# Will this change to a Trainium2 kernel pass its check?

The kernel runs 3 model parts in a row (lintf, moonenc, read2) on the 8 cores of one Trainium2 chip. It is written with Tile and Bass and kept as a source tree under src/, which a build step joins into one file. The check builds it, runs it in the instruction-level simulator with the race detector on, and compares the outputs with a reference. The source before the change passes.

## The change

~~~diff
--- a/src/lintf/merge.py
+++ b/src/lintf/merge.py
@@ -14,9 +14,10 @@
         mm.chain(pe, banks.bank(K.pairs, n)[:96, :], [(K.c.ident1[:], L.xo[:, 512 * n : 512 * n + 512])], stop=False)
 def columns(K):
     pe, act, c = K.pe, K.act, K.c
+    pe.wait_ge(K.vec, 2)
     for n in ("l.b_mup", "m.g_a0", "m.g_m0", "m.g_a1", "m.g_m1"):
         pe.wait_ge(K.ring[N[n] % RING], 16 * (N[n] // RING + 1))
-    up, gains = banks.half(K.pairs, 2)[:, :8], banks.half(K.pairs, 3)[: MC.KP, :16]
+    up, gains = banks.half(K.pairs, 6)[:, :8], banks.half(K.pairs, 7)[: MC.KP, :16]
     vectors.turn(pe, c, up, C.VEC_UP, 1, 512, 4)
     vectors.turn(pe, c, gains, MC.VEC, 4, MC.D, MC.KB).then_inc(K.vec, 1)
     act.wait_ge(K.vec, 3)
--- a/src/lintf/mix.py
+++ b/src/lintf/mix.py
@@ -1,17 +1,18 @@
 from src.common import banks, exchange, mm
 from src.common.names import AF, OP, P
 from src.lintf.project import DONE, V
-PE = {"scores": (1, 5), "k": (3, 7), "states": (4, 9), "out": (8, 10), "turned": (11, 12)}
+PE = {"k": (1, 6), "scores": (2, 7), "states": (4, 9), "out": (5, 10), "turned": (11, 12)}
 AC = {"k": (1, 4), "states": (3, 6), "turned": (7, 8)}
 TURNED_K = (range(3), range(3, 5))
 SLOTS = (range(3), range(3, 5))
-SCORES, OUT, TURNED = ((4, 6), (4, 5)), (2, 6), (3, 7)
+KTURN, SCORES, OUT, TURNED = (2, 0), ((3, 0), (4, 5)), (2, 6), (3, 7)
 def turned_k(K, g):
     pe, act, L, M = K.pe, K.act, K.l, K.lm
     tiles = TURNED_K[g]
-    out = banks.half(K.pairs, 0)
-    pe.wait_ge(M.dv1, DONE[g]["k"])
-    pe.wait_ge(*((M.ac2, AC["k"][0]) if g else (M.ac1, 18)))
+    out = banks.half(K.pairs, KTURN[g])
+    pe.wait_ge(M.dv1, DONE[1]["k"] if g else 27)
+    if g:
+        pe.wait_ge(M.dv2, 2)
     mm.turn(pe, K.c.ident, [(out[:, n * P : (n + 1) * P], L.kT[:, c * P : (c + 1) * P]) for n, c in enumerate(tiles)]).then_inc(M.pe2, 1)
     act.wait_ge(M.pe2, PE["k"][g])
     dst = L.ktok[:, tiles[0] : tiles[-1] + 1, :].rearrange("p c e -> p (c e)")
@@ -19,7 +20,8 @@
 def scores(K, g):
     pe, L, M = K.pe, K.l, K.lm
     pe.wait_ge(M.dv1, DONE[g]["q"])
-    pe.wait_ge(*((M.dv2, 2) if g else (M.ac1, V[0])))
+    if g == 0:
+        pe.wait_ge(M.ac1, 16)
     for i in range(3):
         tok = slice((3 * g + i) * P, (3 * g + i + 1) * P)
         for h in range(2):
@@ -40,8 +42,7 @@
     act.wait_ge(K.made, 11)
     pe.wait_ge(M.ac2, AC["k"][g])
     pe.wait_ge(M.ac1, V[g])
-    if g:
-        pe.wait_ge(M.ac2, AC["states"][0])
+    pe.wait_ge(*((M.ac2, AC["states"][0]) if g else (M.ac1, 18)))
     acc = banks.bank(K.pairs, 1)
     for s in slots:
         out = acc[:, (s - slots[0]) * 130 : (s - slots[0] + 1) * 130]
@@ -56,8 +57,6 @@
     pe, L, M = K.pe, K.l, K.lm
     pe.wait_ge(M.dv2, 2 * g + 2)
     pe.wait_ge(M.ac1, V[g])
-    if g == 0:
-        pe.wait_ge(K.vec, 5)
     for i in range(3 * g, 3 * g + 3):
         tok = slice(i * P, (i + 1) * P)
         out = banks.bank(K.pairs, OUT[g])[:, (i % 3) * 130 : (i % 3 + 1) * 130]
--- a/src/lintf/program.py
+++ b/src/lintf/program.py
@@ -16,46 +16,46 @@
     norm1.rows(K)
     norm1.turns(K, 0)
     norm1.columns(K)
-    spin(7, 3)
     norm1.turns(K, 1)
-    spin(7, 1)
+    merge.columns(K)
     norm1.turns(K, 2)
-    spin(7, 2)
+    spin(4, 2)
     norm1.out(K, 0, K.act, range(8))
     project.sums(K, 0, "kqv")
     project.elu_act(K, 0)
     project.elu_dve(K, 0, "k")
     for i in range(3, 6):
         norm1.turns(K, i)
-    spin(7, 2)
+    spin(7, 3)
     norm1.out(K, 1, K.dve, range(4, 8))
     norm1.out(K, 1, K.act, range(4))
     project.v_out(K, 0)
     project.elu_dve(K, 0, "q")
-    project.sums(K, 1, "kq")
-    mix.scores(K, 0)
+    def between():
+        mix.turned_k(K, 0)
+        mix.scores(K, 0)
+    project.sums(K, 1, "kq", between)
     for h in range(2):
         mix.masked(K, 0, h)
-    mix.turned_k(K, 0)
+    mix.states(K, 0)
     project.elu_act(K, 1)
     project.sums(K, 1, "v")
-    mix.states(K, 0)
     project.v_out(K, 1)
-    project.elu_dve(K, 1, "k")
-    project.elu_dve(K, 1, "q")
-    merge.columns(K)
+    mix.outputs(K, 0)
+    for s in "kq":
+        project.elu_dve(K, 1, s)
+    mix.turned_k(K, 1)
     mix.scores(K, 1)
     for h in range(2):
         mix.masked(K, 1, h)
-    mix.turned_k(K, 1)
-    mix.outputs(K, 0)
     mix.states(K, 1)
     mix.divided(K, 0)
-    spin(3, 1)
+    spin(2, 1)
     mix.outputs(K, 1)
     mix.divided(K, 1)
     mix.turned(K, 0)
     merge.residual(K)
+    spin(5, 2)
     mix.turned(K, 1)
     mix.send(K)
 def run(K):
--- a/src/lintf/project.py
+++ b/src/lintf/project.py
@@ -21,7 +21,7 @@
             for n in ("b_" + s, "w" + s):
                 pe.wait_ge(K.ring[N["l." + n] % RING], 16 * (N["l." + n] // RING + 1))
     else:
-        pe.wait_ge(M.dv2 if "v" in names else M.dv1, 2 if "v" in names else DONE[0]["k"])
+        pe.wait_ge(M.ac1 if "v" in names else M.dv1, V[0] if "v" in names else DONE[0]["k"])
     for s in names:
         bias = K.c.rows[row, BIAS[s] : BIAS[s] + P]
         out = acc[s].rearrange("p (i t) -> p i t", i=3)
--- a/src/order.py
+++ b/src/order.py
@@ -1,7 +1,10 @@
+EARLY = ("l.g_a", "l.b_a", "l.g_m", "l.b_m", "l.b_mup", "m.g_a0", "m.g_m0", "m.g_a1", "m.g_m1")
+FIRST = (
+    "l.x0", "l.x1", "l.x2", "l.x3", "l.b_k", "l.b_q", "l.b_v", "l.wk", "l.wq", "l.x4", "l.wv", "l.x5",
+    "l.b_o", "l.wo0", "l.wo1", "l.wu0", "l.wu1", "l.wd", "l.b_mdown", "m.b_dn",
+)
 OWN = ("l.xo", "m.cos", "m.sin")
 REST = (
-    "l.x0", "l.x1", "l.x2", "l.g_a", "l.b_a", "l.g_m", "l.b_m", "l.b_k", "l.b_q", "l.b_v", "l.wk", "l.wq", "l.x3", "l.wv", "l.x4", "l.x5",
-    "l.b_mup", "m.g_a0", "m.g_m0", "m.g_a1", "m.g_m1", "l.b_o", "l.b_mdown", "m.b_dn", "l.wo0", "l.wo1", "l.wu0", "l.wu1", "l.wd",
     ("lm", "land_mix", 16), ("lm", "out_mix", 16), "m.up0", "m.b_up0",
     ("lm", "land_h3", 16), ("lm", "out_h", 64), "r.tab0", "m.wq0", "m.wk0", "m.wv0",
     ("lm", "land_p3", 16), ("lm", "out_p", 64), "m.wo0", "r.tab1",
@@ -10,6 +13,5 @@
     ("mm", "land_qkv1", 16), ("mm", "out_qkv1", 32), "m.dn1", "r.g_m", "r.g_out", "r.tab3",
     ("mm", "land_mix1", 16), ("mm", "out_mix1", 16), "r.tab4", "r.gate", "r.up", "r.tab5", "r.wd",
 )
-_NAMES = [x for x in REST if isinstance(x, str)]
-N = {name: n for n, name in enumerate(_NAMES[:16] + list(OWN) + _NAMES[16:])}
+N = {name: n for n, name in enumerate(EARLY + FIRST + OWN + tuple(x for x in REST if isinstance(x, str)))}
 
--- a/src/schedule.py
+++ b/src/schedule.py
@@ -28,11 +28,12 @@
     K.ins = {n: {k[len(n) + 1 :]: v for k, v in ins.items() if k.startswith(n + "_")} for n in ("lintf", "moonenc", "read2")}
     return K
 def weights(K):
-    pid = K.act.partition_id()
-    own = lintf_loads.own(K.l, K.ins["lintf"], pid) | moonenc_loads.own(K.c, K.ins["moonenc"], pid)
-    stream.run(K.act, K, order.OWN, order.N, own)
     loads = lintf_loads.loads(K.l, K.c, K.ins["lintf"]) | moonenc_loads.loads(K.m, K.c, K.ins["moonenc"]) | read2_loads.loads(K.r, K.ins["read2"])
-    stream.run(K.sp, K, order.REST, order.N, loads)
+    stream.run(K.act, K, order.EARLY, order.N, loads)
+    stream.run(K.sp, K, order.FIRST, order.N, loads)
+    pid = K.sp.partition_id()
+    loads |= lintf_loads.own(K.l, K.ins["lintf"], pid) | moonenc_loads.own(K.c, K.ins["moonenc"], pid)
+    stream.run(K.sp, K, order.OWN + order.REST, order.N, loads)
 def spread_results(K, y0, y1):
     K.pool.wait_ge(K.rm.land_h2, 16)
     exchange.gather(K.pool, y0[:, :, :], K.l.y[:], K.rm.land_y0, K.rm.sent, "R p f -> S R p f")
~~~

## Review

The diff reorders the mixing phase and moves PSUM halves for the key turns, scores and columns. This look reads lines 1 to 80 of src/lintf/mix.py, which the diff's hunks name: which bank does each step write, and which semaphore counts does each step wait for and raise?

~~~text
$ cat -n src/lintf/mix.py | sed -n '1,80p'
1	from src.common import banks, exchange, mm
2	from src.common.names import AF, OP, P
3	from src.lintf.project import DONE, V
4	PE = {"scores": (1, 5), "k": (3, 7), "states": (4, 9), "out": (8, 10), "turned": (11, 12)}
5	AC = {"k": (1, 4), "states": (3, 6), "turned": (7, 8)}
6	TURNED_K = (range(3), range(3, 5))
7	SLOTS = (range(3), range(3, 5))
8	SCORES, OUT, TURNED = ((4, 6), (4, 5)), (2, 6), (3, 7)
9	def turned_k(K, g):
10	    pe, act, L, M = K.pe, K.act, K.l, K.lm
11	    tiles = TURNED_K[g]
12	    out = banks.half(K.pairs, 0)
13	    pe.wait_ge(M.dv1, DONE[g]["k"])
14	    pe.wait_ge(*((M.ac2, AC["k"][0]) if g else (M.ac1, 18)))
15	    mm.turn(pe, K.c.ident, [(out[:, n * P : (n + 1) * P], L.kT[:, c * P : (c + 1) * P]) for n, c in enumerate(tiles)]).then_inc(M.pe2, 1)
16	    act.wait_ge(M.pe2, PE["k"][g])
17	    dst = L.ktok[:, tiles[0] : tiles[-1] + 1, :].rearrange("p c e -> p (c e)")
18	    act.activation(dst, out[:, : len(tiles) * P], AF.Copy).then_inc(M.ac2, 1)
19	def scores(K, g):
20	    pe, L, M = K.pe, K.l, K.lm
21	    pe.wait_ge(M.dv1, DONE[g]["q"])
22	    pe.wait_ge(*((M.dv2, 2) if g else (M.ac1, V[0])))
23	    for i in range(3):
24	        tok = slice((3 * g + i) * P, (3 * g + i + 1) * P)
25	        for h in range(2):
26	            rows = slice(64 * h, 64 * h + 64)
27	            out = banks.bank(K.pairs, SCORES[g][h])[:, i * P : (i + 1) * P]
28	            m = pe.matmul(out, L.kT[rows, tok], L.qT[rows, tok], start=True, stop=True, skip_group_check=True)
29	            if i == 2:
30	                m.then_inc(M.pe2, 1)
31	def masked(K, g, h):
32	    dve, L, M = K.dve, K.l, K.lm
33	    dve.wait_ge(M.pe2, PE["scores"][g] + h)
34	    src = banks.bank(K.pairs, SCORES[g][h])[:, : 3 * P].rearrange("p (i t) -> p i t", t=P)
35	    mask = K.c.mask[:].unsqueeze(1).to_broadcast([P, 3, P])
36	    dve.tensor_tensor(L.A[:, h, 3 * g : 3 * g + 3, :], src, mask, OP.mult).then_inc(M.dv2, 1)
37	def states(K, g):
38	    pe, act, L, M = K.pe, K.act, K.l, K.lm
39	    slots = SLOTS[g]
40	    act.wait_ge(K.made, 11)
41	    pe.wait_ge(M.ac2, AC["k"][g])
42	    pe.wait_ge(M.ac1, V[g])
43	    if g:
44	        pe.wait_ge(M.ac2, AC["states"][0])
45	    acc = banks.bank(K.pairs, 1)
46	    for s in slots:
47	        out = acc[:, (s - slots[0]) * 130 : (s - slots[0] + 1) * 130]
48	        last = mm.chain(pe, out, [(L.ktok[:, c, :], L.va[:, c].rearrange("p h e -> p (h e)")) for c in range(s + 1)])
49	    last.then_inc(M.pe2, 1)
50	    act.wait_ge(M.pe2, PE["states"][g])
51	    src = acc[:, : len(slots) * 130].rearrange("p (s e) -> p s e", e=130)
52	    for h in range(2):
53	        rows, cols = slice(64 * h, 64 * h + 64), slice(65 * h, 65 * h + 65)
54	        act.activation(L.state[rows, slots[0] : slots[-1] + 1, cols], src[rows, :, cols], AF.Copy).then_inc(M.ac2, 1)
55	def outputs(K, g):
56	    pe, L, M = K.pe, K.l, K.lm
57	    pe.wait_ge(M.dv2, 2 * g + 2)
58	    pe.wait_ge(M.ac1, V[g])
59	    if g == 0:
60	        pe.wait_ge(K.vec, 5)
61	    for i in range(3 * g, 3 * g + 3):
62	        tok = slice(i * P, (i + 1) * P)
63	        out = banks.bank(K.pairs, OUT[g])[:, (i % 3) * 130 : (i % 3 + 1) * 130]
64	        for h in range(2):
65	            last = mm.chain(pe, out[:, 65 * h : 65 * h + 65], [(L.A[:, h, i, :], L.va[:, i, h, :])], start=h == 0, stop=i == 0)
66	        if i in (1, 4):
67	            pe.wait_ge(M.ac2, AC["states"][g])
68	        if i:
69	            last = mm.chain(pe, out, [(L.qT[:, tok], L.state[:, i - 1, :])], start=False)
70	    last.then_inc(M.pe2, 1)
71	def divided(K, g):
72	    dve, L, M = K.dve, K.l, K.lm
73	    dve.wait_ge(M.pe2, PE["out"][g])
74	    tiles = slice(3 * g, 3 * g + 3)
75	    out = banks.bank(K.pairs, OUT[g])[:, :390].rearrange("p (i h e) -> p i h e", i=3, h=2)
76	    den = L.den[:, tiles, :]
77	    dve.tensor_scalar(den, out[:, :, :, 64], 1e-6, None, OP.add).then_inc(M.dv2, 1)
78	    dve.wait_ge(M.dv2, 3 * g + 5)
79	    dve.reciprocal(den, den).then_inc(M.dv2, 1)
80	    dve.wait_ge(M.dv2, 3 * g + 6)
~~~

The step lines show turned_k writing half 0, scores banks 4 and 6 or 4 and 5, states bank 1, outputs banks 2 and 6, with counts on pe2, ac2, dv2. Line 3 imports DONE and V from src/lintf/project.py, which the diff also edits. Which PSUM halves do the projection sums hold, which engines read them, and what do dv1 27, ac1 16 and ac1 18 stand for?

~~~text
$ cat -n src/lintf/project.py | sed -n '1,80p'
1	from src.common import banks
2	from src.common.names import AF, OP, P
3	from src.common.stream import RING
4	from src.lintf import config as C
5	from src.order import N
6	BANKS = ({"q": 4, "k": 5, "v": 6}, {"q": 7, "k": 5, "v": 6})
7	SUMS = ({"k": 4, "q": 5, "v": 6}, {"k": 10, "q": 11, "v": 12})
8	RELU = ({"k": 11, "q": 12}, {"k": 20, "q": 21})
9	DONE = ({"k": 25, "q": 30}, {"k": 31, "q": 32})
10	V = (19, 24)
11	BIAS = {"q": 0, "k": P, "v": 2 * P}
12	ORDER = (range(8), (4, 0, 5, 1, 6, 2, 7, 3))
13	def sums(K, g, names, meanwhile=None):
14	    pe, L, M = K.pe, K.l, K.lm
15	    row = slice(C.ROW_QK, C.ROW_QK + 1)
16	    ones = K.c.ones[row, :].unsqueeze(1).to_broadcast([1, 3, P])
17	    acc = {s: banks.bank(K.pairs, BANKS[g][s])[:, : C.HALF] for s in names}
18	    if g == 0:
19	        pe.wait_ge(K.vec, 2)
20	        for s in names:
21	            for n in ("b_" + s, "w" + s):
22	                pe.wait_ge(K.ring[N["l." + n] % RING], 16 * (N["l." + n] // RING + 1))
23	    else:
24	        pe.wait_ge(M.dv2 if "v" in names else M.dv1, 2 if "v" in names else DONE[0]["k"])
25	    for s in names:
26	        bias = K.c.rows[row, BIAS[s] : BIAS[s] + P]
27	        out = acc[s].rearrange("p (i t) -> p i t", i=3)
28	        left, right = (K.c.ones[row, :], bias.unsqueeze(1).to_broadcast([1, 3, P])) if s == "v" else (bias, ones)
29	        pe.matmul(out, left, right, start=True, stop=False, skip_group_check=True)
30	    for n, j in enumerate(ORDER[g]):
31	        if n == 4 and meanwhile:
32	            meanwhile()
33	        if g == 0:
34	            pe.wait_ge(M.ac1, 3 + j)
35	        elif "k" in names:
36	            pe.wait_ge(M.ac1 if j < 4 else M.dv1, 15 + j if j < 4 else 22 + j)
37	        stop = n == 7
38	        for s in names:
39	            w = {"q": L.wq, "k": L.wk, "v": L.wv}[s][:, j, :]
40	            if s != "v":
41	                last = pe.matmul(acc[s], w, L.hT[:, j, g * C.HALF : (g + 1) * C.HALF], start=False, stop=stop, skip_group_check=True)
42	            else:
43	                for i in range(3):
44	                    tokens = L.hT[:, j, g * C.HALF + i * P : g * C.HALF + (i + 1) * P]
45	                    last = pe.matmul(acc[s][:, i * P : (i + 1) * P], tokens, w, start=False, stop=stop, skip_group_check=True)
46	            if stop:
47	                last.then_inc(M.pe1, 1)
48	def elu_act(K, g):
49	    act, L, M = K.act, K.l, K.lm
50	    for s in "kq":
51	        act.wait_ge(M.pe1, SUMS[g][s])
52	        if g == 1:
53	            act.wait_ge(M.dv1, DONE[0][s])
54	        src = banks.bank(K.pairs, BANKS[g][s])[:, : C.HALF]
55	        act.activation(L.e[:, "qk".index(s), :], src, AF.Relu, scale=-1.0).then_inc(M.ac1, 1)
56	    for s in "kq":
57	        e = L.e[:, "qk".index(s), :]
58	        act.wait_ge(M.ac1, RELU[g][s])
59	        act.activation(e, e, AF.Exp, scale=-1.0).then_inc(M.ac1, 1)
60	def elu_dve(K, g, s):
61	    dve, L, M = K.dve, K.l, K.lm
62	    out = (L.qT if s == "q" else L.kT)[:, g * C.HALF : (g + 1) * C.HALF]
63	    src = banks.bank(K.pairs, BANKS[g][s])[:, : C.HALF]
64	    dve.wait_ge(M.ac1, RELU[g][s] + 2)
65	    dve.scalar_tensor_tensor(out, src, 1.0, L.e[:, "qk".index(s), :], OP.add, OP.max).then_inc(M.dv1, 1)
66	def v_out(K, g):
67	    act, L, M = K.act, K.l, K.lm
68	    act.wait_ge(M.pe1, SUMS[g]["v"])
69	    act.wait_ge(K.made, 11)
70	    src = banks.bank(K.pairs, BANKS[g]["v"])[:, : C.HALF].rearrange("p (i h e) -> p i h e", i=3, h=2)
71	    act.activation(L.va[:, 3 * g : 3 * g + 3, :, 0:64], src, AF.Copy).then_inc(M.ac1, 1)
~~~

The mix.py lines show that the bank numbers pass through banks.bank and banks.half, imported at line 1 from src/common. The diff moves columns to halves 6 and 7 and mixes half and bank indices. Which PSUM bytes does each number denote, and do half n and bank n name the same bank?

~~~text
$ cat -n src/common/banks.py | sed -n '1,40p'
1	from src.common.names import BF, F32, P
2	def place(nc):
3	    return [nc.alloc_psum_tensor(f"pair{k}", [P, 2, 512], F32) for k in range(4)]
4	def bank(pairs, k):
5	    return pairs[k // 2][:, k % 2, :]
6	def half(pairs, k):
7	    return pairs[k // 2][:, k % 2, :].bitcast(BF)
~~~

The mix.py lines show K.vec 5 guarding outputs of group 0, a wait that the diff removes while moving columns earlier. This look opens src/lintf/merge.py from its hunk: which K.vec counts does columns raise, which engine reads its two halves, and which later steps wait for the results?

~~~text
$ cat -n src/lintf/merge.py | sed -n '1,60p'
1	from src.common import banks, exchange, mm, norm, vectors
2	from src.common.names import AF, OP
3	from src.common.stream import RING
4	from src.lintf import config as C
5	from src.lintf import mix
6	from src.moonenc import config as MC
7	from src.order import N
8	def residual(K):
9	    pe, L = K.pe, K.l
10	    pe.wait_ge(K.lm.ac2, mix.AC["states"][1])
11	    for n in ("xo", "b_o"):
12	        pe.wait_ge(K.ring[N["l." + n] % RING], 16 * (N["l." + n] // RING + 1))
13	    for n in range(2):
14	        mm.chain(pe, banks.bank(K.pairs, n)[:96, :], [(K.c.ident1[:], L.xo[:, 512 * n : 512 * n + 512])], stop=False)
15	def columns(K):
16	    pe, act, c = K.pe, K.act, K.c
17	    for n in ("l.b_mup", "m.g_a0", "m.g_m0", "m.g_a1", "m.g_m1"):
18	        pe.wait_ge(K.ring[N[n] % RING], 16 * (N[n] // RING + 1))
19	    up, gains = banks.half(K.pairs, 2)[:, :8], banks.half(K.pairs, 3)[: MC.KP, :16]
20	    vectors.turn(pe, c, up, C.VEC_UP, 1, 512, 4)
21	    vectors.turn(pe, c, gains, MC.VEC, 4, MC.D, MC.KB).then_inc(K.vec, 1)
22	    act.wait_ge(K.vec, 3)
23	    vectors.out(act, c.cols[:, C.B_UP : C.B_UP + 4], up, 1, 4).then_inc(K.vec, 1)
24	    vectors.out(act, c.cols[: MC.KP, MC.GAIN : MC.GAIN + 16], gains, 4, MC.KB).then_inc(K.vec, 1)
25	def sums(K):
26	    pe, L, M = K.pe, K.l, K.lm
27	    pe.wait_ge(M.land_mix, 16)
28	    for n in ("wo0", "wo1"):
29	        pe.wait_ge(K.ring[N["l." + n] % RING], 16 * (N["l." + n] // RING + 1))
30	    for n in range(2):
31	        at = slice(512 * n, 512 * n + 512)
32	        mm.chain(pe, banks.bank(K.pairs, n)[:96, :], [(L.mixA[:, r, :], L.wo[:, r, at]) for r in range(8)], start=False).then_inc(M.pe3, 1)
33	def normed(K):
34	    dve, act, pool, L, M = K.dve, K.act, K.pool, K.l, K.lm
35	    half = [banks.bank(K.pairs, n)[:96, :] for n in range(2)]
36	    st, mv, rstd, nmr = L.st[:96, 0], L.mv[:96, 0], L.rstd[:96, 0:1], L.nmr[:96, 0:1]
37	    for n in range(2):
38	        dve.wait_ge(M.pe3, 1 + n)
39	        last = norm.moments(dve, st[:, n : n + 1], half[n], 512)
40	    last.then_inc(M.dv3, 1)
41	    dve.wait_ge(M.dv3, 1)
42	    dve.bn_aggr(mv, st).then_inc(M.dv3, 1)
43	    dve.wait_ge(M.dv3, 2)
44	    dve.tensor_scalar(mv[:, 1:2], mv[:, 1:2], C.EPS, None, OP.add).then_inc(M.dv3, 1)
45	    pool.wait_ge(M.dv3, 3)
46	    norm.inverse(pool, rstd, mv[:, 1:2], K.c.half[:96]).then_inc(M.po3, 1)
47	    dve.wait_ge(M.po3, 1)
48	    norm.minus(dve, nmr, mv[:, 0:1], rstd).then_inc(M.dv3, 1)
49	    norm.center(dve, L.xh2[:, :512], half[0], mv[:, 0:1], rstd).then_inc(M.dv3, 1)
50	    act.wait_ge(M.dv3, 4)
51	    norm.center_act(act, L.xh2[:, 512:], half[1], nmr, rstd).then_inc(M.ac3, 1)
52	def turned(K):
53	    pe, act, dve, L, M, c = K.pe, K.act, K.dve, K.l, K.lm, K.c.cols
54	    pe.wait_ge(M.dv3, 5)
55	    pe.wait_ge(M.ac3, 1)
56	    x = L.xh2[:].rearrange("p (c j) -> p j c", j=8)
57	    for n, blocks in enumerate((range(5), range(5, 8))):
58	        out = banks.half(K.pairs, 2 + n)
59	        mm.turn(pe, K.c.ident, [(out[:, (j % 5) * 96 : (j % 5 + 1) * 96], x[:, j, :]) for j in blocks]).then_inc(M.pe3, 1)
60	    dve.wait_ge(M.pe3, 3)
~~~

The mix.py lines show waits on ac1 and dv1, which other steps of the program raise. The diff reorders src/lintf/program.py and passes a function between to project.sums. In which order do the steps stand before the change, and what does spin do?

~~~text
$ cat -n src/lintf/program.py | sed -n '1,75p'
1	from src.common import banks, exchange, warm
2	from src.common.names import AF
3	from src.lintf import merge, mix, mlp, norm1, project
4	from src.moonenc import program as moonenc
5	from src.moonenc.project import tables
6	from src.read2 import fill
7	from src.read2.config import WINDOWS
8	def start(K):
9	    K.c.make(K.pool, K.made)
10	    K.pool.memset(K.l.va[:], 1.0).then_inc(K.made, 1)
11	    K.pool.memset(K.l.state[:], 0.0).then_inc(K.made, 1)
12	    exchange.credit(K.pool, K.lm.ready, K.lm.out_ready)
13	    K.c.picker(K.nc, K.made)
14	    K.pe.wait_ge(K.made, 3)
15	def heads(K, spin):
16	    norm1.rows(K)
17	    norm1.turns(K, 0)
18	    norm1.columns(K)
19	    spin(7, 3)
20	    norm1.turns(K, 1)
21	    spin(7, 1)
22	    norm1.turns(K, 2)
23	    spin(7, 2)
24	    norm1.out(K, 0, K.act, range(8))
25	    project.sums(K, 0, "kqv")
26	    project.elu_act(K, 0)
27	    project.elu_dve(K, 0, "k")
28	    for i in range(3, 6):
29	        norm1.turns(K, i)
30	    spin(7, 2)
31	    norm1.out(K, 1, K.dve, range(4, 8))
32	    norm1.out(K, 1, K.act, range(4))
33	    project.v_out(K, 0)
34	    project.elu_dve(K, 0, "q")
35	    project.sums(K, 1, "kq")
36	    mix.scores(K, 0)
37	    for h in range(2):
38	        mix.masked(K, 0, h)
39	    mix.turned_k(K, 0)
40	    project.elu_act(K, 1)
41	    project.sums(K, 1, "v")
42	    mix.states(K, 0)
43	    project.v_out(K, 1)
44	    project.elu_dve(K, 1, "k")
45	    project.elu_dve(K, 1, "q")
46	    merge.columns(K)
47	    mix.scores(K, 1)
48	    for h in range(2):
49	        mix.masked(K, 1, h)
50	    mix.turned_k(K, 1)
51	    mix.outputs(K, 0)
52	    mix.states(K, 1)
53	    mix.divided(K, 0)
54	    spin(3, 1)
55	    mix.outputs(K, 1)
56	    mix.divided(K, 1)
57	    mix.turned(K, 0)
58	    merge.residual(K)
59	    mix.turned(K, 1)
60	    mix.send(K)
61	def run(K):
62	    def spin(bank, count):
63	        warm.spin(K.pe, K.c.ident, banks.bank(K.pairs, bank), count)
64	    start(K)
65	    spin(4, 15)
66	    heads(K, spin)
67	    spin(5, 12)
68	    merge.sums(K)
69	    spin(5, 10)
70	    merge.normed(K)
71	    merge.turned(K)
72	    merge.spread(K)
73	    tables(K)
74	    moonenc.prepare(K)
75	    K.act.preload_act_table(AF.Gelu_apprx_tanh)
~~~

banks.py answered that half n and bank n share one PSUM bank. program.py and project.py showed the order, and merge.py line 22 waits for vec 3. Hazards: columns' halves 6 and 7 against norm1.turns and spin; scores in bank 3; half 2 turns against norm1; FIRST and EARLY ring counts; vec counts. Which banks, and which of ac1, dv1 and pe1, does norm1 use?

~~~text
$ cat -n src/lintf/norm1.py | sed -n '1,80p'
1	from src.common import banks, mm, norm, vectors
2	from src.common.names import AF, OP
3	from src.common.stream import RING
4	from src.lintf import config as C
5	from src.order import N
6	def columns(K):
7	    pe, act, c = K.pe, K.act, K.c
8	    for n in ("g_a", "b_a", "g_m", "b_m"):
9	        pe.wait_ge(K.ring[N["l." + n] % RING], 16 * (N["l." + n] // RING + 1))
10	    psum = banks.half(K.pairs, 5)
11	    vectors.turn(pe, c, psum, C.VEC, 4, C.D, 8).then_inc(K.vec, 1)
12	    act.wait_ge(K.vec, 1)
13	    vectors.out(act, c.cols[:, :32], psum, 4, 8).then_inc(K.vec, 1)
14	def stats(K, i):
15	    dve, L, M, n = K.dve, K.l, K.lm, N[f"l.x{i}"]
16	    dve.wait_ge(K.ring[n % RING], 16 * (n // RING + 1))
17	    norm.moments(dve, L.st[:, i % 2], L.x[:, i, :], C.D).then_inc(M.dv1, 1)
18	def rows(K):
19	    dve, pool, act, L, M = K.dve, K.pool, K.act, K.l, K.lm
20	    stats(K, 0)
21	    for i in range(C.TILES):
22	        mv, mean, var, rstd = L.mv[:, i], L.mv[:, i, 0:1], L.mv[:, i, 1:2], L.rstd[:, i : i + 1]
23	        dve.wait_ge(M.dv1, max(4 * i, 1))
24	        dve.bn_aggr(mv, L.st[:, i % 2]).then_inc(M.dv1, 1)
25	        dve.wait_ge(M.dv1, 4 * i + 2)
26	        dve.tensor_scalar(var, var, C.EPS, None, OP.add).then_inc(M.dv1, 1)
27	        pool.wait_ge(M.dv1, 4 * i + 3)
28	        norm.inverse(pool, rstd, var, K.c.half[:]).then_inc(M.po1, 1)
29	        if i < 5:
30	            stats(K, i + 1)
31	        dve.wait_ge(M.po1, i + 1)
32	        if i < 2:
33	            norm.minus(dve, L.nmr[:, i : i + 1], mean, rstd).then_inc(M.dv1, 1)
34	            act.wait_ge(M.dv1, 4 * i + 5)
35	            norm.center_act(act, L.xh[:, i, :], L.x[:, i, :], L.nmr[:, i : i + 1], rstd).then_inc(M.ac1, 1)
36	        else:
37	            if i > 2:
38	                dve.wait_ge(M.pe1, i - 2)
39	            norm.center(dve, L.xh[:, i % 3, :], L.x[:, i, :], mean, rstd).then_inc(M.dv1, 1)
40	def turns(K, i):
41	    pe, L, M = K.pe, K.l, K.lm
42	    pe.wait_ge(M.ac1 if i < 2 else M.dv1, i + 1 if i < 2 else min(4 * i + 5, 24))
43	    x = L.xh[:, i % 3, :].rearrange("p (c j) -> p j c", j=8)
44	    for b in range(4):
45	        if i == 3:
46	            pe.wait_ge(M.ac1, 2 * b + 4)
47	        out = banks.half(K.pairs, b)[:, :768].rearrange("p (j i c) -> p j i c", j=2, i=3)
48	        last = mm.turn(pe, K.c.ident, [(out[:, j, i % 3, :], x[:, 2 * b + j, :]) for j in range(2)])
49	    last.then_inc(M.pe1, 1)
50	def out(K, g, engine, blocks):
51	    c, L, M = K.c.cols, K.l, K.lm
52	    engine.wait_ge(K.vec, 2)
53	    engine.wait_ge(M.pe1, 3 if g == 0 else 9)
54	    for j in blocks:
55	        src = banks.half(K.pairs, j // 2)[:, (j % 2) * C.HALF : (j % 2 + 1) * C.HALF]
56	        dst, gain, bias = L.hT[:, j, g * C.HALF : (g + 1) * C.HALF], c[:, C.G_A[j] : C.G_A[j] + 1], c[:, C.B_A[j] : C.B_A[j] + 1]
57	        if engine is K.act:
58	            engine.activation(dst, src, AF.Identity, scale=gain, bias=bias).then_inc(M.ac1, 1)
59	        else:
60	            engine.tensor_scalar(dst, src, gain, bias, OP.mult, OP.add).then_inc(M.dv1, 1)
~~~

norm1.out(K, 1) reads halves 0 to 3, with ac1 15 to 18 and dv1 26 to 29. Bank 6 is open: project.py line 29 writes its v bias after vec 2, while merge.py line 23 reads half 6 and raises vec to 4. The ring counts from project.py line 3 are open too. How are RING and the loads in stream ordered, and where else is vec used?

~~~text
$ grep -rnE 'RING|K\.vec\b|K\.ring|ring\[|def run\(|wait_ge\(.*ring|then_inc\(.*ring|stream\.run|\.vec =' src
src/schedule.py:23:    K.pairs, K.ring, K.c = banks.place(nc), stream.ring(tc), Consts(nc)
src/schedule.py:24:    K.made, K.vec, K.end, K.end2, K.gone, K.gone2 = (tc.alloc_semaphore(n) for n in ("made", "vec", "end", "end2", "gone", "gone2"))
src/schedule.py:33:    stream.run(K.act, K, order.OWN, order.N, own)
src/schedule.py:35:    stream.run(K.sp, K, order.REST, order.N, loads)
src/schedule.py:54:def run(tc, ins, outs):
src/common/stream.py:1:RING = 16
src/common/stream.py:3:    return [tc.alloc_semaphore(f"load{k}") for k in range(RING)]
src/common/stream.py:4:def run(queue, K, names, numbers, loads):
src/common/stream.py:11:        if n >= RING:
src/common/stream.py:12:            queue.wait_ge(K.ring[n % RING], 16 * (n // RING))
src/common/stream.py:13:        queue.dma_start(*loads[name]).then_inc(K.ring[n % RING], 16)
src/common/consts.py:13:        self.vec = z.put("vec", [P, 1024], BF)
src/moonenc/mlp.py:3:from src.common.stream import RING
src/moonenc/mlp.py:9:    K.pe.wait_ge(K.ring[n % RING], 16 * (n // RING + 1))
src/moonenc/project.py:3:from src.common.stream import RING
src/moonenc/project.py:10:        pool.wait_ge(K.ring[N["m." + n] % RING], 16 * (N["m." + n] // RING + 1))
src/moonenc/project.py:23:        pe.wait_ge(K.ring[load % RING], 16 * (load // RING + 1))
src/moonenc/attend.py:80:def run(K, l):
src/moonenc/program.py:13:def run(K):
src/read2/readout.py:98:def run(K):
src/read2/mlp.py:3:from src.common.stream import RING
src/read2/mlp.py:8:    engine.wait_ge(K.ring[n % RING], 16 * (n // RING + 1))
src/read2/fill.py:3:from src.common.stream import RING
src/read2/fill.py:22:        pe.wait_ge(K.ring[load % RING], 16 * (load // RING + 1))
src/lintf/norm1.py:3:from src.common.stream import RING
src/lintf/norm1.py:9:        pe.wait_ge(K.ring[N["l." + n] % RING], 16 * (N["l." + n] // RING + 1))
src/lintf/norm1.py:11:    vectors.turn(pe, c, psum, C.VEC, 4, C.D, 8).then_inc(K.vec, 1)
src/lintf/norm1.py:12:    act.wait_ge(K.vec, 1)
src/lintf/norm1.py:13:    vectors.out(act, c.cols[:, :32], psum, 4, 8).then_inc(K.vec, 1)
src/lintf/norm1.py:16:    dve.wait_ge(K.ring[n % RING], 16 * (n // RING + 1))
src/lintf/norm1.py:52:    engine.wait_ge(K.vec, 2)
src/lintf/mix.py:60:        pe.wait_ge(K.vec, 5)
src/lintf/mlp.py:3:from src.common.stream import RING
src/lintf/mlp.py:12:            pe.wait_ge(K.ring[load % RING], 16 * (load // RING + 1))
src/lintf/mlp.py:24:        act.wait_ge(K.vec, 5)
src/lintf/mlp.py:33:        pe.wait_ge(K.ring[N["l.wd"] % RING], 16 * (N["l.wd"] // RING + 1))
src/lintf/mlp.py:56:    pe.wait_ge(K.ring[N["l.b_mdown"] % RING], 16 * (N["l.b_mdown"] // RING + 1))
src/lintf/project.py:3:from src.common.stream import RING
src/lintf/project.py:19:        pe.wait_ge(K.vec, 2)
src/lintf/project.py:22:                pe.wait_ge(K.ring[N["l." + n] % RING], 16 * (N["l." + n] // RING + 1))
(49 lines in all)
~~~

stream.py lines 11 to 13 showed that each load from number 16 on waits for its ring predecessor; the vec waits are norm1.py 12 and 52, mix.py 60, mlp.py 24 and project.py 19, besides cut-off lines. The bank 6 hazard turns on vectors, which merge.py calls at lines 20 and 23. Which bytes does vectors.out read, and on which engine instruction does its vec increment sit?

~~~text
$ cat -n src/common/vectors.py | sed -n '1,40p'
1	from src.common.names import AF
2	def turn(pe, c, psum, at, n, width, blocks):
3	    src = c.vec[at : at + n, :width].rearrange("v (p j) -> v j p", j=blocks)
4	    step = n + n % 2
5	    for j in range(blocks):
6	        out = psum[: width // blocks, j * step : j * step + n]
7	        last = pe.transpose(out, src[:, j, :], c.ident[at : at + n, at : at + n])
8	    return last
9	def out(act, cols, psum, n, blocks):
10	    step = n + n % 2
11	    src = psum[:, : blocks * step].rearrange("p (j v) -> p j v", v=step)[:, :, :n]
12	    return act.activation(cols.rearrange("p (j v) -> p j v", v=n), src, AF.Copy)
~~~

vectors.out reads columns from 0 of half 6 with one act activation, which carries the vec increment. project.py line 29 starts at the same first byte of bank 6, since banks.py line 7 only bitcasts the bank. Does the race detector judge such a pair by semaphore order or by simulated time, and does it cover PSUM?

~~~text
$ grep -rnE 'race_detect|RaceDetect|vector clock|happens.before|data race|[Rr]ace condition' lib/concourse
(library or docs, not printed)
~~~

The names in race_detector.pyi, at lines 75 and 112, suggest clocks kept per sender; those lines did not state the rule or PSUM coverage. A further hazard from the program.py hunk: spin(2, 1) follows divided(0), which reads bank 2 on dve. Which columns of the bank given to it does warm.spin write, and does it wait?

~~~text
$ grep -rnE '^' src/common/warm.py
1:from src.common.names import P
2:def spin(pe, ident, bank, count):
3:    out = bank.rearrange("p (n c) -> p n c", c=P)
4:    rhs = ident[:].unsqueeze(1).to_broadcast([P, 4, P])
5:    for _ in range(count):
6:        pe.matmul(out, ident[:], rhs, start=True, stop=True)
~~~

warm.py showed that spin writes the full bank and has no wait, so spin(2, 1) against divided(0) on bank 2 is a second open hazard beside half 6. The race_detector.pyi hit at line 112 is the class itself. Does its text order accesses by semaphores rather than by simulated time, and does it track PSUM?

~~~text
$ cat -n lib/concourse/race_detector.pyi | sed -n '110,185p'
(library or docs, not printed)
~~~

Lines 110 to 185 of the stub list methods for an engine's clock and for semaphore updates; they do not mention PSUM, so its coverage stays likely. Still open from the diff is the queue hazard in src/schedule.py: act issues EARLY, then sp issues FIRST, OWN and REST. Where does weights stand relative to the kernel's steps, and what stands ahead on act and sp?

~~~text
$ cat -n src/schedule.py | sed -n '18,75p'
18	from src.read2.plan import Marks as Read2Marks
19	from src.read2.plan import Plan as Read2Plan
20	def setup(tc, ins):
21	    nc = tc.nc
22	    K = SimpleNamespace(tc=tc, nc=nc, pe=nc.tensor, act=nc.scalar, dve=nc.vector, pool=nc.gpsimd, sp=nc.sync)
23	    K.pairs, K.ring, K.c = banks.place(nc), stream.ring(tc), Consts(nc)
24	    K.made, K.vec, K.end, K.end2, K.gone, K.gone2 = (tc.alloc_semaphore(n) for n in ("made", "vec", "end", "end2", "gone", "gone2"))
25	    K.l, K.lm = LintfPlan(nc), LintfMarks(tc)
26	    K.m, K.mm = MoonencPlan(nc, K.l.y), MoonencMarks(tc)
27	    K.r, K.rm = Read2Plan(nc, K.m.y), Read2Marks(tc)
28	    K.ins = {n: {k[len(n) + 1 :]: v for k, v in ins.items() if k.startswith(n + "_")} for n in ("lintf", "moonenc", "read2")}
29	    return K
30	def weights(K):
31	    pid = K.act.partition_id()
32	    own = lintf_loads.own(K.l, K.ins["lintf"], pid) | moonenc_loads.own(K.c, K.ins["moonenc"], pid)
33	    stream.run(K.act, K, order.OWN, order.N, own)
34	    loads = lintf_loads.loads(K.l, K.c, K.ins["lintf"]) | moonenc_loads.loads(K.m, K.c, K.ins["moonenc"]) | read2_loads.loads(K.r, K.ins["read2"])
35	    stream.run(K.sp, K, order.REST, order.N, loads)
36	def spread_results(K, y0, y1):
37	    K.pool.wait_ge(K.rm.land_h2, 16)
38	    exchange.gather(K.pool, y0[:, :, :], K.l.y[:], K.rm.land_y0, K.rm.sent, "R p f -> S R p f")
39	    exchange.gather(K.pool, y1[:, :, :], K.m.y[:], K.rm.land_y1, K.rm.sent, "R p f -> S R p f")
40	    K.sp.wait_ge(K.rm.land_y0, 16)
41	    K.sp.wait_ge(K.rm.land_y1, 16)
42	    K.sp.sem_inc(K.gone, 1)
43	def placed(K):
44	    own = [getattr(K.r, n) for n in K.r.READOUT]
45	    found = []
46	    for plan in (K.c, K.l, K.m, K.r):
47	        for v in vars(plan).values():
48	            found += v if isinstance(v, list) else list(v.values()) if isinstance(v, dict) else [v]
49	    found = [t for t in found if hasattr(t, "alloc_name") and all(t is not o for o in own)]
50	    both = [K.c.ident, K.r.h2A, K.r.rmsA, K.r.tab, K.r.tabT, K.r.tab4, *K.pairs]
51	    results = [K.l.y, K.m.y]
52	    layers = [t[:] for t in found + K.pairs if all(t is not y for y in results)]
53	    return layers, [t[:] for t in results], [t[:] for t in own + both if t is not K.r.finA]
54	def run(tc, ins, outs):
55	    K = setup(tc, ins)
56	    nc = tc.nc
57	    y = [nc.dram_tensor(f"y{n}_all", [8, 96, width], BF) for n, width in ((0, 1024), (1, 416))]
58	    layers, results, readout_only = placed(K)
59	    with tc.tile_critical(name="layers", done={(K.end, 1): layers, (K.gone, 1): [t[:, :, :] for t in y] + results}):
60	        K.act.preload_act_table(AF.Exp)
61	        weights(K)
62	        lintf.run(K)
63	        moonenc.run(K)
64	        read2.enter(K)
65	        fill.wait_all(K, K.pool, len(FILL))
66	        K.pool.sem_inc(K.end, 1)
67	        spread_results(K, *y)
68	    for n in range(2):
69	        nc.sync.dma_start(outs[n].rearrange("(i s r) c -> s i r c", s=8, r=16), y[n][:, :, :].rearrange("s (i r) c -> s i r c", r=16))
70	    tc.no_sync_barrier()
71	    with tc.tile_critical(name="readout", done={(K.end2, 1): readout_only, (K.gone2, 1): [K.r.finA[:]]}):
72	        read2.leave(K)
73	        K.sp.wait_ge(K.rm.land_fin, 16)
74	        K.sp.sem_inc(K.gone2, 1)
75	        for n, sends in (("qkv0", 2), ("qkv1", 2), ("mix0", 1), ("mix1", 1)):
~~~

schedule.py answered the queue question: weights stands ahead of lintf.run inside one tile_critical block; EARLY is numbered 0 to 8, below RING 16. Two PSUM pairs remain unordered on the lines read: half 6, and bank 2 under spin(2, 1). Does the check report a race on either?

## Verdict

1. The change moves merge.columns ahead of norm1.turns(K, 2), to halves 6 and 7; banks.py 4-7 makes half n the same PSUM bank as bank n.
2. Act reads half 6 at merge.py 23 and raises vec to 4. The next PE writer of bank 6 is project.sums(K, 0, "kqv"), whose v accumulator is bank 6 (project.py 6). Line 19 waits for vec 2, which norm1.py 13 reaches before that read; lines 20-22 add load waits. The bias matmul at line 29 precedes the ac1 waits of line 34. turns(K, 2) waits for dv1 13, raised by dve. Nothing orders act's read before the write. Earlier, columns used halves 2 and 3, and vec 5 at mix.py 60 guarded their reuse.
3. spin(3, 1) becomes spin(2, 1). warm.py writes the whole bank without a wait, while divided(0) reads bank 2 on dve (mix.py 73-77). The PE waits in turned_k, scores and states of group 1 do not reach dv2 5: a second race.
4. Closed: the pe2 table matches the new order (1; 2, 3; 4; 5; 6; 7, 8; 9; 10). Half 2 is free at dv1 27, bank 3 at dv1 30, bank 0 at ac1 16, bank 1 at ac1 18. sums v waits for V[0], after v_out(0) reads bank 6.
5. Ring numbers stay consistent through stream.py 11-13. Open: PSUM coverage of the detector, likely given; partition_id on sp, likely accepted.
6. Step 2 weighs most: data race.

Forecast: data race.

## The check

~~~text
tile_stack_lintf_moonenc_read2.py: 41 modules, 1766 lines
E   concourse.bass_interp.WorkerRaceCondition: Worker process crashed during simulation: 1 (exit code 1), 2 (exit code 1), 3 (exit code 1), 4 (exit code 1), 5 (exit code 1), 6 (exit code 1), 7 (exit code 1), 8 (exit code 1)
E   Worker 1 raised bass_rust.PsumBankConflict: PSUM bank conflict (core 0): PE WRITE(pair3) and the earlier PE WRITE(pair3) both use PSUM bank 6, partitions 0-31, and nothing orders them: the earlier instruction is PE instruction #43 and engine PE is only synchronized with PE instructions through #31. PSUM collision: two Tensor Engine matmuls from different row tiles (stationary operands at SBUF partitions 64 and 96, tiling mode 32x128) write the same PSUM bank quadrant (partitions 0-127 and 0-127) without ordering. The PE array runs different row tiles of one tiling mode concurrently; on trn2 this is NRT error 1004 (PSUM_COLLISION) at 4 or more fp32 columns per matmul and silently wrong sums at 1-2 columns. Order the two with a semaphore wait, or put them on different banks. (neuron-cc's scheduler fences such pairs, in a pass concourse does not run; Tile serializes the accesses to each PSUM bank.)
E   Prior Instruction I-478 :  PE Matmult out=[dt.bfloat16@pair3_set+6:[[2048, 128], [1, 1]]] in=[dt.bfloat16@timed_kernel/c_ident_94_set+8256:[[128, 1], [1, 1]], dt.bfloat16@timed_kernel/c_vec_100_set+65539:[[1024, 1], [4, 128]]] start_tensor_calc=True stop_tensor_calc=True is_transpose=True tile_size=(32, 128) tile_position=(64, 0)  layer=timed_kernel
E   Current Instruction I-516 :  PE Matmult out=[dt.float32@pair3_set:[[1024, 128], [1, 384]]] in=[dt.bfloat16@timed_kernel/c_rows_102_set+98560:[[1024, 1], [0, 3], [1, 128]], dt.bfloat16@timed_kernel/c_ones_98_set+12288:[[128, 1], [1, 128]]] start_tensor_calc=True stop_tensor_calc=False tile_size=(32, 128) tile_position=(96, 0)  layer=timed_kernel
E   Prior WRITE AP: PhysicalAccessPattern(ap=[[2048, 128], [1, 1]], offset=7, dtype=dt.bfloat16, dynamic_ap_info=None, memref='pair3', memsetref='pair3_set', shape_register=None, bass_ap=None)
E   Current WRITE AP: PhysicalAccessPattern(ap=[[1024, 128], [1, 384]], offset=0, dtype=dt.float32, dynamic_ap_info=None, memref='pair3', memsetref='pair3_set', shape_register=None, bass_ap=None)
E   Prior Instruction Traceback:
E     File "test_sim_stack_lintf_moonenc_read2.py", line 1161, in test_tile_stack_lintf_moonenc_read2
E       _rtest()
E     File "test_sim_stack_lintf_moonenc_read2.py", line 867, in test_tile_stack_lintf_moonenc_read2
E       _ret = tile_stack_lintf_moonenc_read2_kernel(tc, ins, outs)
E     File "src/main.py:12, in tile_stack_lintf_moonenc_read2_kernel
E       schedule__run(tc, ins, outs)
E     File "src/schedule.py:63, in schedule__run
E       lintf_program__run(K)
E     File "src/lintf/program.py:66, in lintf_program__run
E       lintf_program__heads(K, spin)
E     File "src/lintf/program.py:20, in lintf_program__heads
E       lintf_merge__columns(K)
E     File "src/lintf/merge.py:21, in lintf_merge__columns
E       common_vectors__turn(pe, c, up, lintf_config__VEC_UP, 1, 512, 4)
E     File "src/common/vectors.py:7, in common_vectors__turn
E       last = pe.transpose(out, src[:, j, :], c.ident[at : at + n, at : at + n])
E   Current Instruction Traceback:
E     File "test_sim_stack_lintf_moonenc_read2.py", line 1161, in test_tile_stack_lintf_moonenc_read2
E       _rtest()
E     File "test_sim_stack_lintf_moonenc_read2.py", line 867, in test_tile_stack_lintf_moonenc_read2
E       _ret = tile_stack_lintf_moonenc_read2_kernel(tc, ins, outs)
E     File "src/main.py:12, in tile_stack_lintf_moonenc_read2_kernel
E       schedule__run(tc, ins, outs)
E     File "src/schedule.py:63, in schedule__run
E       lintf_program__run(K)
E     File "src/lintf/program.py:66, in lintf_program__run
E       lintf_program__heads(K, spin)
E     File "src/lintf/program.py:24, in lintf_program__heads
E       lintf_project__sums(K, 0, "kqv")
E     File "src/lintf/project.py:29, in lintf_project__sums
E       pe.matmul(out, left, right, start=True, stop=False, skip_group_check=True)
E   (The other workers' errors are in this exception's `raised`, and on stderr.)
1 failed
~~~

## Finding the cause

The message answered the question with a conflict on bank 6 between two PE writes, from vectors.py 7 and project.py 29; bank 2 was not reached. This look reads the changed src/lintf/mix.py from line 36 on: which dve reads of bank 2 end at which dv2 count, and do turned and send wait on it?

~~~text
$ cat -n src/lintf/mix.py | sed -n '36,108p'
36	    src = banks.bank(K.pairs, SCORES[g][h])[:, : 3 * P].rearrange("p (i t) -> p i t", t=P)
37	    mask = K.c.mask[:].unsqueeze(1).to_broadcast([P, 3, P])
38	    dve.tensor_tensor(L.A[:, h, 3 * g : 3 * g + 3, :], src, mask, OP.mult).then_inc(M.dv2, 1)
39	def states(K, g):
40	    pe, act, L, M = K.pe, K.act, K.l, K.lm
41	    slots = SLOTS[g]
42	    act.wait_ge(K.made, 11)
43	    pe.wait_ge(M.ac2, AC["k"][g])
44	    pe.wait_ge(M.ac1, V[g])
45	    pe.wait_ge(*((M.ac2, AC["states"][0]) if g else (M.ac1, 18)))
46	    acc = banks.bank(K.pairs, 1)
47	    for s in slots:
48	        out = acc[:, (s - slots[0]) * 130 : (s - slots[0] + 1) * 130]
49	        last = mm.chain(pe, out, [(L.ktok[:, c, :], L.va[:, c].rearrange("p h e -> p (h e)")) for c in range(s + 1)])
50	    last.then_inc(M.pe2, 1)
51	    act.wait_ge(M.pe2, PE["states"][g])
52	    src = acc[:, : len(slots) * 130].rearrange("p (s e) -> p s e", e=130)
53	    for h in range(2):
54	        rows, cols = slice(64 * h, 64 * h + 64), slice(65 * h, 65 * h + 65)
55	        act.activation(L.state[rows, slots[0] : slots[-1] + 1, cols], src[rows, :, cols], AF.Copy).then_inc(M.ac2, 1)
56	def outputs(K, g):
57	    pe, L, M = K.pe, K.l, K.lm
58	    pe.wait_ge(M.dv2, 2 * g + 2)
59	    pe.wait_ge(M.ac1, V[g])
60	    for i in range(3 * g, 3 * g + 3):
61	        tok = slice(i * P, (i + 1) * P)
62	        out = banks.bank(K.pairs, OUT[g])[:, (i % 3) * 130 : (i % 3 + 1) * 130]
63	        for h in range(2):
64	            last = mm.chain(pe, out[:, 65 * h : 65 * h + 65], [(L.A[:, h, i, :], L.va[:, i, h, :])], start=h == 0, stop=i == 0)
65	        if i in (1, 4):
66	            pe.wait_ge(M.ac2, AC["states"][g])
67	        if i:
68	            last = mm.chain(pe, out, [(L.qT[:, tok], L.state[:, i - 1, :])], start=False)
69	    last.then_inc(M.pe2, 1)
70	def divided(K, g):
71	    dve, L, M = K.dve, K.l, K.lm
72	    dve.wait_ge(M.pe2, PE["out"][g])
73	    tiles = slice(3 * g, 3 * g + 3)
74	    out = banks.bank(K.pairs, OUT[g])[:, :390].rearrange("p (i h e) -> p i h e", i=3, h=2)
75	    den = L.den[:, tiles, :]
76	    dve.tensor_scalar(den, out[:, :, :, 64], 1e-6, None, OP.add).then_inc(M.dv2, 1)
77	    dve.wait_ge(M.dv2, 3 * g + 5)
78	    dve.reciprocal(den, den).then_inc(M.dv2, 1)
79	    dve.wait_ge(M.dv2, 3 * g + 6)
80	    mix = L.mix[:, tiles, :].rearrange("p i (h e) -> p i h e", h=2)
81	    dve.tensor_tensor(mix, out[:, :, :, 0:64], den.unsqueeze(3).to_broadcast([P, 3, 2, 64]), OP.mult).then_inc(M.dv2, 1)
82	def turned(K, g):
83	    pe, act, L, M = K.pe, K.act, K.l, K.lm
84	    pe.wait_ge(M.dv2, 3 * g + 7)
85	    out = banks.half(K.pairs, TURNED[g])
86	    mm.turn(pe, K.c.ident, [(out[:, n * P : (n + 1) * P], L.mix[:, 3 * g + n, :]) for n in range(3)]).then_inc(M.pe2, 1)
87	    act.wait_ge(M.pe2, PE["turned"][g])
88	    dst = L.mixT[:, :, 3 * g : 3 * g + 3, :].rearrange("p s i r -> p i s r")
89	    act.activation(dst, out[:, : 3 * P].rearrange("p (i s r) -> p i s r", i=3, r=16), AF.Copy).then_inc(M.ac2, 1)
90	def send(K):
91	    pool, L, M = K.pool, K.l, K.lm
92	    pool.wait_ge(M.ready, 16)
93	    pool.wait_ge(M.ac2, AC["turned"][1])
94	    exchange.scatter(pool, L.mixA[:], L.mixT[:].rearrange("p s i r -> p s (i r)"), M.land_mix, M.out_mix, "R p S f -> S p R f")
~~~

mix.py 76-81 answered that dve reads bank 2 until dv2 reaches 7; turned waits for that at line 84, after the spin, and send does not wait on dv2. Both unordered pairs now rest on printed lines. Do a wait for vec 5 in project.sums and a spin back on bank 3 let the check pass?

The message names two PE writes in bank 6: the transpose of vectors.py 7, called by merge.columns at merge.py 21 of the changed source, and the v bias matmul of project.py 29. They use row tiles 64 and 96. The change moved columns to half 6 ahead of project.sums(K, 0, "kqv"), but project.py 19 still waits for vec 2, which comes before those transposes; vec 3 marks their end on PE, and vec 4 and 5 mark act's reads (merge.py 22-25 there). A wait for vec 5 orders both the writes and the reads. The change also turned spin(3, 1) into spin(2, 1), which overwrites bank 2 while divided(0) may read it up to dv2 7 (mix.py 76-81). Bank 3 is free there: masked(0, 0) read it, and outputs(0) waited for dv2 2.

~~~diff
--- a/src/lintf/program.py
+++ b/src/lintf/program.py
@@ -50,7 +50,7 @@
         mix.masked(K, 1, h)
     mix.states(K, 1)
     mix.divided(K, 0)
-    spin(2, 1)
+    spin(3, 1)
     mix.outputs(K, 1)
     mix.divided(K, 1)
     mix.turned(K, 0)
--- a/src/lintf/project.py
+++ b/src/lintf/project.py
@@ -16,7 +16,7 @@
     ones = K.c.ones[row, :].unsqueeze(1).to_broadcast([1, 3, P])
     acc = {s: banks.bank(K.pairs, BANKS[g][s])[:, : C.HALF] for s in names}
     if g == 0:
-        pe.wait_ge(K.vec, 2)
+        pe.wait_ge(K.vec, 5)
         for s in names:
             for n in ("b_" + s, "w" + s):
                 pe.wait_ge(K.ring[N["l." + n] % RING], 16 * (N["l." + n] // RING + 1))
~~~

The check likely passes. The wait for vec 5 removes the conflict on bank 6 and covers act's read of half 7, and the spin on bank 3 meets no live reader. The least certain part is the load order on sp, which this run has not yet exercised to the end.

~~~text
tile_stack_lintf_moonenc_read2.py: 41 modules, 1766 lines
Relative error of output 0 in the simulator: 3.095e-03
Relative error of output 1 in the simulator: 3.554e-03
Relative error of output 2 in the simulator: 9.596e-03
1 passed
~~~

The fix was run again with one part left out at a time (lines of the changed kernel):
- src/lintf/program.py:53: needed; without it: E   concourse.bass_interp.WorkerRaceCondition: Worker process crashed during simulation: 1 (exit code 1), 2 (exit code 1), 3 (exit code 1), 4 (exit code 1), 5 (exit code 1), 6 (exit code 1), 7 (exit c
- src/lintf/project.py:19: needed; without it: E   concourse.bass_interp.WorkerRaceCondition: Worker process crashed during simulation: 1 (exit code 1), 2 (exit code 1), 3 (exit code 1), 4 (exit code 1), 5 (exit code 1), 6 (exit code 1), 7 (exit c

## Why

The change moved merge.columns to halves 6 and 7, ahead of project.sums(K, 0, "kqv"), whose v accumulator is bank 6. project.py 19 still waited for vec 2, reached before the transposes of columns. The first run reported a PsumBankConflict on bank 6 between two PE writes (row tiles 64 and 96): the transpose of vectors.py 7 and the bias matmul of project.py 29. Act's read of half 6 was unordered too, but the message does not name it. Also, spin(2, 1) could overwrite bank 2 while divided(0) read it. Both repairs together passed; leaving out either gave a WorkerRaceCondition, printed without its pair; no run tried vec 3 or 4.

In these runs, PE's first reuse of a bank written by merge.columns passed behind a vec 5 wait, standing in outputs(0) before the change and in project.sums after the repair, and failed behind vec 2.

Read before the verdict: src/lintf/mix.py:1-80, src/lintf/project.py:1-80, src/common/banks.py:1-40, src/lintf/merge.py:1-60, src/lintf/program.py:1-75, src/lintf/norm1.py:1-80, src/common/vectors.py:1-40, lib/concourse/race_detector.pyi:110-185, src/schedule.py:18-75.
